# Will this change to a Trainium2 kernel pass its check?

The kernel runs 3 model parts in a row (siglip, confl, internlm) on the 8 cores of one Trainium2 chip. It is written with Tile and Bass and kept as a source tree under src/, which a build step joins into one file. The check builds it, runs it in the instruction-level simulator with the race detector on, and compares the outputs with a reference. The source before the change passes.

## The change

~~~diff
--- /dev/null
+++ b/src/common/order.py
@@ -0,0 +1,7 @@
+def sems(e, stage, *names):
+    return [e.tc.alloc_semaphore(f"{stage}_{n}") for n in names]
+def aps(*tensors):
+    return [t[:] for t in tensors]
+def banks(e, *numbers):
+    return [e.A.bank[b][:] for b in numbers]
+
--- a/src/siglip/norm_in.py
+++ b/src/siglip/norm_in.py
@@ -1,25 +1,56 @@
 from concourse import mybir
+from src.common.order import aps, banks, sems
 from src.siglip.config import EPS, K
 OP, AF = mybir.AluOpType, mybir.ActivationFunctionType
 def norm_in(e):
     nc, s, A = e.nc, e.sg, e.A
-    st = s.small[:, 0:18].rearrange("p (a b) -> p a b", a=3)
-    for t in range(4):
-        mv, rstd, nmr = s.small[:, 20 + 4 * t : 22 + 4 * t], s.small[:, 22 + 4 * t : 23 + 4 * t], s.small[:, 23 + 4 * t : 24 + 4 * t]
+    dv, po, ac, pe = sems(e, "sg_in", "dv", "po", "ac", "pe")
+    def stat(t):
+        st = s.small[:, 18 * (t % 2) : 18 * (t % 2) + 18].rearrange("p (a b) -> p a b", a=3)
         for j in range(3):
-            nc.vector.bn_stats(st[:, j, :], s.xin[:, t, j * 384 : (j + 1) * 384])
-        nc.vector.bn_aggr(mv, s.small[:, 0:18])
-        nc.vector.tensor_scalar(rstd, mv[:, 1:2], EPS, None, op0=OP.add)
-        nc.gpsimd.tensor_tensor(rstd, rstd, e.c.mhalf[:, 0:1], OP.pow)
-        nc.vector.scalar_tensor_tensor(nmr, mv[:, 0:1], -1.0, rstd, op0=OP.mult, op1=OP.mult)
-        nc.scalar.activation(s.xn[:, t, :], s.xin[:, t, :], AF.Identity, bias=nmr, scale=rstd)
-    for k in range(K):
-        ps = A.bf(k % 4, 4, 128)
+            op = nc.vector.bn_stats(st[:, j, :], s.xin[:, t, j * 384 : (j + 1) * 384])
+        op.then_inc(dv, 1)
+    def col(t, n):
+        return s.small[:, 40 + 4 * t + n : 41 + 4 * t + n]
+    done = {
+        (dv, 4 * 4 + 5): aps(s.xin, s.small, s.cols, s.hT),
+        (ac, 4 + 4): aps(s.xn, s.hT, s.xin, s.small, s.cols),
+        (po, 4): aps(e.c.mhalf, s.small),
+        (pe, 5): aps(s.xn, e.c.ident_b),
+    }
+    done[(dv, 4 * 4 + 5)] += banks(e, 0, 2, 4)
+    done[(ac, 4 + 4)] += banks(e, 1, 3)
+    with e.tc.tile_critical(done=done):
+        stat(0)
         for t in range(4):
-            nc.tensor.transpose(ps[:, t, :], s.xn[:, t, k * 128 : (k + 1) * 128], e.c.ident_b[:])
-        src, g, b = ps.rearrange("p t f -> p (t f)"), s.cols[:, k : k + 1], s.cols[:, 9 + k : 10 + k]
-        if k % 2:
-            nc.scalar.activation(s.hT[:, k, :], src, AF.Identity, bias=b, scale=g)
-        else:
-            nc.vector.tensor_scalar(s.hT[:, k, :], src, g, b, op0=OP.mult, op1=OP.add)
+            mv = s.small[:, 40 + 4 * t : 42 + 4 * t]
+            nc.vector.wait_ge(dv, 4 * t + 1)
+            nc.vector.bn_aggr(mv, s.small[:, 18 * (t % 2) : 18 * (t % 2) + 18]).then_inc(dv, 1)
+            nc.vector.wait_ge(dv, 4 * t + 2)
+            nc.vector.tensor_scalar(col(t, 2), col(t, 1), EPS, None, op0=OP.add).then_inc(dv, 1)
+            nc.gpsimd.wait_ge(dv, 4 * t + 3)
+            nc.gpsimd.tensor_tensor(col(t, 3), col(t, 2), e.c.mhalf[:, 0:1], OP.pow).then_inc(po, 1)
+            if t < 3:
+                st = s.small[:, 18 * ((t + 1) % 2) : 18 * ((t + 1) % 2) + 18].rearrange("p (a b) -> p a b", a=3)
+                for j in range(3):
+                    nc.vector.bn_stats(st[:, j, :], s.xin[:, t + 1, j * 384 : (j + 1) * 384])
+            nc.vector.wait_ge(po, t + 1)
+            nc.vector.scalar_tensor_tensor(col(t, 2), col(t, 0), -1.0, col(t, 3), op0=OP.mult, op1=OP.mult).then_inc(dv, 2 if t < 3 else 1)
+            nc.scalar.wait_ge(dv, 4 * t + 4)
+            nc.scalar.activation(s.xn[:, t, :], s.xin[:, t, :], AF.Identity, bias=col(t, 2), scale=col(t, 3)).then_inc(ac, 1)
+            nc.tensor.wait_ge(ac, t + 1)
+            for k in range(K):
+                ps = A.bf(k // 2, 2, 4, 128)[:, k % 2, t, :]
+                op = nc.tensor.transpose(ps, s.xn[:, t, k * 128 : (k + 1) * 128], e.c.ident_b[:])
+                if t == 3 and (k % 2 or k == K - 1):
+                    op.then_inc(pe, 1)
+        for k in range(K):
+            src = A.bf(k // 2, 2, 512)[:, k % 2, :]
+            g, b = s.cols[:, k : k + 1], s.cols[:, 9 + k : 10 + k]
+            if k // 2 % 2:
+                nc.scalar.wait_ge(pe, k // 2 + 1)
+                nc.scalar.activation(s.hT[:, k, :], src, AF.Identity, bias=b, scale=g).then_inc(ac, 1)
+            else:
+                nc.vector.wait_ge(pe, k // 2 + 1)
+                nc.vector.tensor_scalar(s.hT[:, k, :], src, g, b, op0=OP.mult, op1=OP.add).then_inc(dv, 1)
 
~~~

## Review

The change rewrites norm_in in src/siglip/norm_in.py as one tile_critical block with hand-placed semaphores. The first question is which files the source tree holds and where the siglip stage lies in it.

~~~text
$ wc -l src/*
    1 src/NAME
  206 src/build.py
   45 src/common/arena.py
   32 src/common/attn.py
   34 src/common/consts.py
   16 src/common/exchange.py
   37 src/common/ffn.py
   20 src/common/norm.py
   29 src/common/proj.py
   12 src/confl/attn.py
   13 src/confl/config.py
   38 src/confl/conv.py
   22 src/confl/ffn.py
   50 src/confl/load.py
   10 src/confl/out.py
   59 src/confl/plan.py
   22 src/confl/proj.py
   36 src/confl/qkv.py
   38 src/internlm/attn.py
   19 src/internlm/cache.py
    6 src/internlm/config.py
   12 src/internlm/load.py
   11 src/internlm/out.py
   31 src/internlm/plan.py
   39 src/internlm/qkv.py
   28 src/main.py
   40 src/schedule.py
   10 src/siglip/attn.py
    7 src/siglip/config.py
   16 src/siglip/ffn.py
   26 src/siglip/load.py
   24 src/siglip/norm_in.py
   39 src/siglip/plan.py
   15 src/siglip/proj.py
   18 src/siglip/qkv.py
 1061 total
~~~

The file list shows 35 files. The question here is how wide s.small is, and where xin, xn, hT, cols and small are placed by the siglip plan.

~~~text
$ cat -n src/siglip/plan.py | sed -n '1,39p'
1	from src.common.arena import ACT, BF, CONST, F32, MID, W_A
2	from src.siglip.config import K, W
3	PLAN = {
4	    "rows": (MID + 8192, [128, 128], BF),
5	    "cols": (CONST + 1824, [128, 72], F32),
6	    "rs": (CONST + 2112, [128, 80], F32),
7	    "wqkv": (W_A, [128, K, 432], BF),
8	    "wo": (W_A + 7776, [128, K, 1152], BF),
9	    "wup": (W_A + 28512, [128, K, 538], BF),
10	    "wdown": (W_A + 38208, [128, 5, 1152], BF),
11	    "xin": (ACT, [128, 4, 1152], BF),
12	    "xn": (ACT + 9216, [128, 4, 1152], BF),
13	    "hT": (ACT + 18432, [128, K, 512], BF),
14	    "qk": (ACT + 27648, [128, 4, 512], BF),
15	    "v": (ACT + 31744, [128, 4, 2, 73], BF),
16	    "P": (ACT + 32928, [128, 2, 512], BF),
17	    "PT": (ACT + 34976, [128, 2, 4, 512], BF),
18	    "small": (ACT + 43168, [128, 128], F32),
19	    "mixs": (ACT + 44416, [64, 8, 144], BF),
20	    "mixr": (ACT + 46720, [64, 8, 144], BF),
21	    "xo": (ACT + 49024, [64, 1152], BF),
22	    "mixT": (ACT + 51328, [128, K, W], BF),
23	    "x1": (ACT, [128, K, W], F32),
24	    "xb": (ACT + 2304, [128, K, W], F32),
25	    "cen": (ACT + 4608, [128, K, W], F32),
26	    "sq": (ACT + 6912, [128, K, W], BF),
27	    "h": (ACT + 8064, [128, K, W], BF),
28	    "hall": (ACT + 9216, [128, 8, K * W], BF),
29	    "hid": (ACT + 18432, [128, 5, 512], BF),
30	    "send0": (ACT + 27648, [128, 8, 192], BF),
31	    "send1": (ACT + 30720, [128, 8, 192], BF),
32	    "send2": (ACT + 33792, [128, 8, 192], BF),
33	    "recv0": (ACT + 36864, [128, 8, 192], BF),
34	    "recv1": (ACT + 39936, [128, 8, 192], BF),
35	    "recv2": (ACT + 43008, [128, 8, 192], BF),
36	    "yT": (ACT + 47232, [128, K, W], BF),
37	    "yn": (ACT + 48384, [64, 1152], BF),
38	    "yall": (MID + 12288, [64, 8, 1152], BF),
39	}
~~~

The plan gives small 128 float32 columns, so column 55 fits; xn and hT do not overlap. The question here is how the arena defines bank and bf, and whether other tensors can share the bytes of a bank.

~~~text
$ cat -n src/common/arena.py | sed -n '1,45p'
1	from concourse import mybir
2	BF, F32 = mybir.dt.bfloat16, mybir.dt.float32
3	SIZE = {BF: 2, F32: 4}
4	BASE = 16512
5	TOTAL = 212_800
6	CONST = 0
7	W_A = 6144
8	W_B = 55872
9	W_C = 72256
10	KT = 96832
11	MID = 129600
12	ACT = 160320
13	def nbytes(shape, dtype):
14	    n = SIZE[dtype]
15	    for d in shape[1:]:
16	        n *= d
17	    return n
18	class Arena:
19	    def __init__(self, nc):
20	        self.nc, self.placed = nc, {}
21	        self.slab = nc.alloc_sbuf_tensor("slab", [128, TOTAL + 32], mybir.dt.uint8)
22	        self.bank = [nc.alloc_psum_tensor(f"bank{i}", [128, 512], F32) for i in range(8)]
23	    def place(self, name, shape, dtype, offset):
24	        end = offset + nbytes(shape, dtype)
25	        assert offset % 32 == 0 and end <= TOTAL, (name, offset, end)
26	        self.placed[name] = (offset, end)
27	        return self.nc.alloc_sbuf_tensor_at(name, list(shape), dtype, offset=BASE + offset)
28	    def place_all(self, plan, prefix=""):
29	        return Placed({k: self.place(prefix + k, s, d, o) for k, (o, s, d) in plan.items()})
30	    def f32(self, b, *shape):
31	        return view(self.bank[b][:], shape)
32	    def bf(self, b, *shape):
33	        return view(self.bank[b][:].bitcast(BF), shape)
34	class Placed:
35	    def __init__(self, tensors):
36	        self.__dict__.update(tensors)
37	def view(ap, shape):
38	    n = 1
39	    for d in shape:
40	        n *= d
41	    ap = ap[:, 0:n]
42	    if len(shape) == 1:
43	        return ap
44	    names = "abcd"[: len(shape)]
45	    return ap.rearrange(f"p ({' '.join(names)}) -> p {' '.join(names)}", **dict(zip(names, shape)))
~~~

The question here is what the schedule emits around norm_in and whether it surrounds it with priorities or other streams.

~~~text
$ cat -n src/schedule.py | sed -n '1,40p'
1	from src.confl import attn as cf_attn, conv, ffn as cf_ffn, load as cf_load, out as cf_out, proj as cf_proj, qkv as cf_qkv
2	from src.internlm import attn as il_attn, cache as il_cache, load as il_load, out as il_out, qkv as il_qkv
3	from src.siglip import attn as sg_attn, ffn as sg_ffn, load as sg_load, norm_in, proj as sg_proj, qkv as sg_qkv
4	def run(e):
5	    sg_load.activations(e)
6	    sg_load.vectors(e)
7	    sg_load.weights(e)
8	    cf_load.weights_first(e)
9	    norm_in.norm_in(e)
10	    sg_qkv.qkv(e)
11	    sg_attn.attention(e)
12	    cf_load.vectors(e)
13	    cf_load.rotary(e)
14	    il_cache.keys(e)
15	    sg_proj.residual_in(e)
16	    sg_proj.project(e)
17	    il_load.vectors(e)
18	    sg_ffn.ffn(e)
19	    sg_ffn.output(e)
20	    s = e.cf
21	    cf_ffn.half(e, "f1", e.sg.yT[:, 0:8, :], s.f1up, s.f1down, s.xf)
22	    cf_load.weights_second(e)
23	    cf_qkv.halo(e)
24	    cf_qkv.qkv(e)
25	    cf_load.diagonals(e)
26	    cf_attn.attention(e)
27	    cf_proj.window(e)
28	    cf_proj.project(e)
29	    conv.gate(e)
30	    il_cache.values(e)
31	    il_load.weights(e)
32	    conv.taps(e)
33	    conv.finish(e)
34	    cf_ffn.half(e, "f2", s.xf[:], s.f2up, s.f2down, s.xf)
35	    cf_out.output(e)
36	    il_qkv.norm(e)
37	    il_qkv.qkv(e)
38	    il_attn.scores(e)
39	    il_attn.mix(e)
40	    il_out.output(e)
~~~

The body of norm_in is now a tile_critical block with a done dictionary. Which docs pages describe tile_critical and done?

~~~text
$ grep -rnE 'tile_critical|done=|done dict' docs
(library or docs, not printed)
~~~

The schedule shows program order. The question here is what docs say of completion order on one engine: whether a later instruction's increment proves that earlier ones, here bn_stats and transposes, have finished.

~~~text
$ grep -rnE 'in order|in-order|same engine|pipelin|retire' docs
(library or docs, not printed)
~~~

The grep in docs points to programming-models/02-tile.md for critical sections. What does Tile require and enforce when done is given?

~~~text
$ cat -n docs/trainium-docs/programming-models/02-tile.md | sed -n '114,180p'
(library or docs, not printed)
~~~

By 02-tile.md line 160, Tile warns and keeps the drains when a tensor written in the context, or one placed by alloc_sbuf_tensor_at, is missing from done, and likewise when a sem_clear or a dma_reset stands in the body; by line 163, it refuses to compile when done lists memory other than a tile whose bytes overlap those of a pool or of some non-alias tensor. The grep in docs points to programming-models/02-tile.md line 312 and 330 for constraints on critical bodies. What else can hang or be refused, such as DVE quadrant starts or transposes?

~~~text
$ cat -n docs/trainium-docs/programming-models/02-tile.md | sed -n '296,345p'
(library or docs, not printed)
~~~

02-tile.md line 323 recommends, for SBUF tensors of one's own on the same bytes, aliases inside an nc.sbuf_tensor that has no other use and is kept open until the context ends; arena.py allocates a slab with nc.alloc_sbuf_tensor and places its tensors by offset. The whole norm_in caller side needs its next stage. The question here is which engines read hT after the block and with which banks.

~~~text
$ cat -n src/siglip/qkv.py | sed -n '1,18p'
1	from concourse import mybir
2	from src.siglip.config import DH, K
3	AF = mybir.ActivationFunctionType
4	def qkv(e):
5	    nc, s, A = e.nc, e.sg, e.A
6	    for i in range(4):
7	        ps = A.f32(i, 512)[0:DH]
8	        for k in range(K):
9	            nc.tensor.matmul(ps, lhsT=s.wqkv[:, k, i * DH : (i + 1) * DH], rhs=s.hT[:, k, :], start=k == 0, stop=k == K - 1)
10	        nc.scalar.activation(s.qk[0:DH, i, :], ps, AF.Identity, bias=s.cols[0:DH, 68 + i : 69 + i])
11	    nc.gpsimd.memset(s.v[:, :, :, DH : DH + 1], 1.0)
12	    for t in range(4):
13	        ps = A.f32(4 + t, 2, DH)
14	        for k in range(K):
15	            nc.tensor.matmul(
16	                ps.rearrange("p h e -> p (h e)"), lhsT=s.hT[:, k, t * 128 : (t + 1) * 128], rhs=s.wqkv[:, k, 288:432], start=k == 0, stop=k == K - 1
17	            )
18	        nc.vector.tensor_copy(s.v[:, t, :, 0:DH], ps)
~~~

Which of the docs' lines state that one engine finishes instructions in order, so a later increment covers earlier bn_stats?

~~~text
$ grep -rnE 'program order|finish(es)? in|complet(e|es|ion) in|own engine|every earlier|earlier instructions' docs/trainium-docs
(library or docs, not printed)
~~~

The order grep pointed to programming-models/01-bass.md line 204. Which same-engine pairs need a wait in raw Bass, and does an increment cover earlier instructions?

~~~text
$ cat -n docs/trainium-docs/programming-models/01-bass.md | sed -n '186,226p'
(library or docs, not printed)
~~~

The order grep pointed to memories/02-psum.md line 210. What do the lines there say of transposes that write one bank in turns and of a bank read after the last write?

~~~text
$ cat -n docs/trainium-docs/memories/02-psum.md | sed -n '195,225p'
(library or docs, not printed)
~~~

01-bass.md line 203 says that waits within an engine are often required; in 02-psum.md, line 210 calls the ScalarE, VectorE and GpSimdE queues strict FIFO, line 214 has an increment attached to an engine instruction fire at its completion, and line 206 guards PSUM by bank and quadrant, or simply by bank. The counts close on the read lines. What does the check of the changed kernel return?

## Verdict

1. The change turns norm_in into a tile_critical body with done; before, Tile derived each wait.
2. Counts: dv = 1 + 3*4 + 3 (the double increments for t<3) + 5 (k=0,1,4,5,8) = 21; ac = 4 + 4 (k=2,3,6,7) = 8; po = 4; pe = 5 (k=1,3,5,7,8). All equal the done values, and each wait's value is reached by increments that do not depend on that wait.
3. bn_stats of t+1 carry no increment. The later scalar_tensor_tensor raises dv from 4t+3 to 4t+5, and bn_aggr waits for 4(t+1)+1. 02-psum.md lines 210 and 214 describe FIFO engines and increments at completion. This risk weighs most; it likely closes. That the race detector credits earlier instructions was not read.
4. Statistics use columns 0-35, results 40-55, of 128 in plan.py line 18. Before bn_stats reuses a half, bn_aggr of t-1 has been waited for. Column 2 is overwritten only after po.
5. PSUM: each bank holds 2*4*128 bf16 = 2048 bytes. Readers wait for pe of the bank's last transpose, so PE and readers do not meet in one bank.
6. Exit: qkv.py reads hT and writes banks 0-3 and later 4-7; hT and the banks that the body uses, 0-4, are listed under dv or ac. Each operand of the body is listed, and the body holds no sem_clear or dma_reset.
7. xin, xn and hT are disjoint. The slab of arena.py line 21 resembles the pattern of 02-tile.md line 323; the refusal rule of line 163 stays slightly open.

Forecast: passes.

## The check

~~~text
tile_stack_siglip_confl_internlm.py: 34 modules, 927 lines
Relative error of output 0 in the simulator: 3.580e-03
Relative error of output 1 in the simulator: 4.733e-03
Relative error of output 2 in the simulator: 6.135e-03
1 passed
~~~

## What the pass rests on

The check passed with 34 modules and three outputs within tolerance, but it names no reason. The order that weighs most is bn_stats of t+1 before bn_aggr. Does lowering that wait for t above 0 to 4t-1, reached by tensor_scalar before bn_stats, produce a race?

For t above 0, the wait of bn_aggr on dv >= 4t+1 is met by scalar_tensor_tensor of t-1, issued after the three bn_stats that carry no increment, so it is what proves their writes to small complete. With 4t-1 for t above 0, the value is already reached by tensor_scalar of t-1, issued ahead of those bn_stats. Nothing then orders their writes with the read by bn_aggr on the same vector engine, and the race detector should report it on sg_small.

~~~diff
--- a/src/siglip/norm_in.py
+++ b/src/siglip/norm_in.py
@@ -24,7 +24,7 @@
         stat(0)
         for t in range(4):
             mv = s.small[:, 40 + 4 * t : 42 + 4 * t]
-            nc.vector.wait_ge(dv, 4 * t + 1)
+            nc.vector.wait_ge(dv, 4 * t - 1 if t else 1)
             nc.vector.bn_aggr(mv, s.small[:, 18 * (t % 2) : 18 * (t % 2) + 18]).then_inc(dv, 1)
             nc.vector.wait_ge(dv, 4 * t + 2)
             nc.vector.tensor_scalar(col(t, 2), col(t, 1), EPS, None, op0=OP.add).then_inc(dv, 1)
~~~

Data race: the race detector reports a RaceCondition on sg_small between bn_stats and bn_aggr on the vector engine at t = 1; counts stay reachable, so no deadlock.

~~~text
tile_stack_siglip_confl_internlm.py: 34 modules, 927 lines
E   concourse.bass_interp.WorkerRaceCondition: Worker process crashed during simulation: 1 (exit code 1), 2 (exit code 1), 3 (exit code 1), 4 (exit code 1), 5 (exit code 1), 6 (exit code 1), 7 (exit code 1), 8 (exit code 1)
E   Worker 1 raised bass_rust.RaceCondition: Single-core race (core 0)
E   READ(timed_kernel/sg_small_115) without proper synchronization with prior op WRITE(timed_kernel/sg_small_115) which is DVE instruction #11, but this READ is only synchronized with DVE instructions through #10.
E   Prior Instruction I-278 : DVE BNStats out=[dt.float32@timed_kernel/sg_small_115_set+18:[[128, 128], [1, 6]]] in=[dt.bfloat16@timed_kernel/sg_xin_108_set+1152:[[4608, 128], [1, 384]]]  layer=timed_kernel
E   Current Instruction I-296 : DVE BNStatsAggregate wait:S[sg_in_dv]>=3 out=[dt.float32@timed_kernel/sg_small_115_set+44:[[128, 128], [1, 2]]] in=[dt.float32@timed_kernel/sg_small_115_set+18:[[128, 128], [1, 18]]]  update:S[sg_in_dv]++1 layer=timed_kernel
E   Prior WRITE AP: PhysicalAccessPattern(ap=[[128, 128], [1, 6]], offset=18, dtype=dt.float32, dynamic_ap_info=None, memref='timed_kernel/sg_small_115', memsetref='timed_kernel/sg_small_115_set', shape_register=None, bass_ap=None)
E   Current READ AP: PhysicalAccessPattern(ap=[[128, 128], [1, 18]], offset=18, dtype=dt.float32, dynamic_ap_info=None, memref='timed_kernel/sg_small_115', memsetref='timed_kernel/sg_small_115_set', shape_register=None, bass_ap=None)
E   Shadow view of prior WRITE:58
E   Shadow view of current READ:65
E   Prior Instruction Traceback:
E     File "test_sim_stack_siglip_confl_internlm.py", line 1161, in test_tile_stack_siglip_confl_internlm
E       _rtest()
E     File "test_sim_stack_siglip_confl_internlm.py", line 867, in test_tile_stack_siglip_confl_internlm
E       _ret = tile_stack_siglip_confl_internlm_kernel(tc, ins, outs)
E     File "src/main.py:28, in tile_stack_siglip_confl_internlm_kernel
E       schedule__run(e)
E     File "src/schedule.py:9, in schedule__run
E       siglip_norm_in__norm_in(e)
E     File "src/siglip/norm_in.py:36, in siglip_norm_in__norm_in
E       nc.vector.bn_stats(st[:, j, :], s.xin[:, t + 1, j * 384 : (j + 1) * 384])
E   Current Instruction Traceback:
E     File "test_sim_stack_siglip_confl_internlm.py", line 1161, in test_tile_stack_siglip_confl_internlm
E       _rtest()
E     File "test_sim_stack_siglip_confl_internlm.py", line 867, in test_tile_stack_siglip_confl_internlm
E       _ret = tile_stack_siglip_confl_internlm_kernel(tc, ins, outs)
E     File "src/main.py:28, in tile_stack_siglip_confl_internlm_kernel
E       schedule__run(e)
E     File "src/schedule.py:9, in schedule__run
E       siglip_norm_in__norm_in(e)
E     File "src/siglip/norm_in.py:28, in siglip_norm_in__norm_in
E       nc.vector.bn_aggr(mv, s.small[:, 18 * (t % 2) : 18 * (t % 2) + 18]).then_inc(dv, 1)
E   caused by RuntimeError: in instruction I-296: OpDebugInfo(OpDebugInfoData { op_name: None, tensorizer_id: None, filename: Some("tile_stack_siglip_confl_internlm.py"), lineno: Some(755), bass_funcname: Some("siglip_norm_in__norm_in"), kernel_name: Some("test_tile_stack_siglip_confl_internlm:timed_kernel"), 
E   (The other workers' errors are in this exception's `raised`, and on stderr.)
1 failed
~~~

## Why

In src/siglip/norm_in.py the three bn_stats of tile t+1 write sg_small without incrementing sg_in_dv. The scalar_tensor_tensor of tile t, issued after them on the vector engine, adds 2 for t below 3 and so reaches 4(t+1)+1, for which the next bn_aggr waits. With that wait lowered to 4t-1 for t above 0, worker 1 raised RaceCondition: the BNStatsAggregate waiting for dv >= 3 read sg_small while synchronized only through DVE instruction #10, and the BNStats write was #11. The runs do not isolate the other waits, the done values or the bank order. In these runs bn_aggr passed where the order after bn_stats was left to Tile, before the change, or given by a covering dv wait, and failed where its dv wait did not cover those writes, although both run on one engine.

Read before the verdict: src/siglip/plan.py:1-39, src/common/arena.py:1-45, src/schedule.py:1-40, docs/trainium-docs/programming-models/02-tile.md:114-180, docs/trainium-docs/programming-models/02-tile.md:296-345, src/siglip/qkv.py:1-18, docs/trainium-docs/programming-models/01-bass.md:186-226, docs/trainium-docs/memories/02-psum.md:195-225.
